# Will this change to a Trainium2 kernel pass its check?

The kernel runs 3 model parts in a row (loftr, wavlm, wan) on the 8 cores of one Trainium2 chip. It is written with Tile and Bass and kept as a source tree under src/, which a build step joins into one file. The check builds it, runs it in the instruction-level simulator with the race detector on, and compares the outputs with a reference. The source before the change passes.

## The change

~~~diff
--- a/src/common/consts.py
+++ b/src/common/consts.py
@@ -14,7 +14,9 @@
     shift = np.eye(P, k=P // 2, dtype=np.float32)
     return np.concatenate([eye, tri, flip, swap, shift], axis=1).astype(ml_dtypes.bfloat16)
 def plan(first, last):
-    return [Buf("consts", (P, len(NAMES) * P), BF16, first, last), Buf("ones", (P, P), BF16, first, last), Buf("half", (P, 1), BF16, first, last), Buf("minus", (1, P), BF16, first, last), Buf("scalars", (P, len(SCALARS)), F32, first, last), Buf("eights", (8, 3, P), F32, first, last)]
+    sizes = {"consts": (P, len(NAMES) * P, BF16), "ones": (P, P, BF16), "half": (P, 1, BF16), "scalars": (P, len(SCALARS), F32)}
+    out = [Buf(name, (rows, cols), dtype, first, last) for name, (rows, cols, dtype) in sizes.items()]
+    return out + [Buf("eights", (8, 3, P), F32, first, last)]
 def eights():
     odd = (np.arange(8) % 2).astype(np.float32)
     return np.stack([np.ones(8, np.float32), 1.0 - odd, odd], axis=1)[:, :, None].repeat(P, axis=2)
@@ -29,8 +31,6 @@
         ones = k.tile("ones")
         k.nc.vector.memset(ones[:], 1.0)
         self.ones = ones[:]
-        k.nc.vector.memset(k.tile("minus")[:], -1.0)
-        self.minus = k.tile("minus")[:]
         k.nc.vector.memset(k.tile("half")[:], 0.5)
         self.half = k.tile("half")[:]
         eight = k.tile("eights")
--- a/src/common/fmnorm.py
+++ b/src/common/fmnorm.py
@@ -36,7 +36,8 @@
     for work in fill[:1]:
         work()
     for s in halves(kt):
-        nc.vector.scalar_tensor_tensor(out=c[:, s, :], in0=across(total[:], kt // 2), scalar=-1.0 / n, in1=x[:, s, :], op0=ALU.mult, op1=ALU.add)
+        mean = across(total[:], kt // 2)
+        nc.vector.scalar_tensor_tensor(out=c[:, s, :], in0=mean, scalar=-1.0 / n, in1=x[:, s, :], op0=ALU.mult, op1=ALU.add)
         nc.scalar.activation(out=sq[:, s, :], in_=c[:, s, :], func=ACT.Square)
     total = feature_sum(k, sq[:], "sqs")
     for work in fill[1:]:
@@ -47,8 +48,9 @@
             nc.vector.tensor_tensor(out=out[:, s, :], in0=c[:, s, :], in1=across(r[:], kt // 2), op=ALU.mult)
         return
     for i in range(kt):
-        nc.vector.scalar_tensor_tensor(out=c[:, i, :], in0=c[:, i, :], scalar=gain[:, i : i + 1], in1=r[:], op0=ALU.mult, op1=ALU.mult)
-        nc.scalar.activation(out=out[i], in_=c[:, i, :], func=ACT.Identity, bias=bias[:, i : i + 1])
+        ci, one = c[:, i, :], slice(i, i + 1)
+        nc.vector.scalar_tensor_tensor(out=ci, in0=ci, scalar=gain[:, one], in1=r[:], op0=ALU.mult, op1=ALU.mult)
+        nc.scalar.activation(out=out[i], in_=ci, func=ACT.Identity, bias=bias[:, one])
     if wide is not None:
         nc.vector.tensor_tensor(out=wide[0], in0=c[:], in1=down(wide[1], t), op=ALU.add)
 
--- a/src/common/matmul.py
+++ b/src/common/matmul.py
@@ -1,7 +1,3 @@
-def accumulate(k, out, pairs):
-    pairs = list(pairs)
-    for i, (lhsT, rhs) in enumerate(pairs):
-        k.nc.tensor.matmul(out, lhsT, rhs, start=i == 0, stop=i == len(pairs) - 1)
 def transpose(k, out, in_):
     n = in_.shape[0]
     k.nc.tensor.transpose(out, in_, k.consts.eye[0:n, 0:n])
--- a/src/wan/attention.py
+++ b/src/wan/attention.py
@@ -1,5 +1,5 @@
 from src.common import attend, qkv, softmax
-from src.common.exchange import gathering, scattering
+from src.common.exchange import scattering
 from src.common.fmnorm import inv_root
 from src.common.kernel import ACT, ALU, F32, P
 from src.common.order import barrier
--- a/src/wan/plan.py
+++ b/src/wan/plan.py
@@ -5,7 +5,7 @@
 from src.common.stream import Load
 from src.common.vectors import whole
 from src.wan.mlp import SPLIT
-from src.wan.config import BLOCKS, D, F, GROUP, HALF, HEADS, KT, MEM, MODS, OWN, PARTS, SENDS, T, TILES, UP, UP_TILES, WIDE
+from src.wan.config import BLOCKS, D, F, GROUP, HALF, HEADS, KT, MEM, MODS, OWN, PARTS, T, TILES, UP, UP_TILES, WIDE
 QKV = 4 * D + WIDE
 def early():
     return [
@@ -70,9 +70,9 @@
 def tail():
     pairs = HEADS // 2
     return [
-        *(Buf(f"n_woA{i}", (D, 8, F // 2), BF16, "n.rope" if i else "w.norm", "n.proj") for i in (0, 1)),
+        *(Buf(f"n_woA{i}", (D, 8, F // 2), BF16, "n.rope", "n.proj") for i in (0, 1)),
         Buf("n_woB", (D, 4, F), BF16, "n.rope", "n.proj"),
-        *(Buf(f"n_wcq{i}", (P, KT, F // BLOCKS), BF16, "n.proj" if i == 2 else "n.rope", "n.query") for i in range(BLOCKS)),
+        *(Buf(f"n_wcq{i}", (P, KT, F // BLOCKS), BF16, "n.proj" if i else "n.rope", "n.query") for i in range(BLOCKS)),
         *(Buf(f"n_wco{i}", (P, KT, F // BLOCKS), BF16, "n.proj", "n.co") for i in range(BLOCKS)),
         Buf("n_res", (P, KT, OWN), F32, "n.proj", "n.proj"),
         Buf("n_x1", (P, KT, OWN), F32, "n.proj", "n.co"),
@@ -92,7 +92,11 @@
         Buf("n_h", (P, KT, OWN), BF16, "n.co", "n.up"),
         Buf("n_y", (P, KT, OWN), BF16, "n.out", "n.out"),
         Buf("n_ysum", (P, KT, OWN), F32, "n.out", "n.out"),
-    ] + fmnorm.plan("n_ln1", HALF, OWN, "w.norm") + fmnorm.plan("n_ln2", KT, OWN, "n.co") + splitmlp.plan(SPLIT, "n.query", "n.co", "n.up", "n.down", "n.out") + [b for j, n in enumerate(PARTS) for b in collect.plan(f"n{j}", OWN, n, "n.down", "n.out")]
+    ] + shared()
+def shared():
+    norms = fmnorm.plan("n_ln1", HALF, OWN, "w.norm") + fmnorm.plan("n_ln2", KT, OWN, "n.co")
+    outputs = [b for j, n in enumerate(PARTS) for b in collect.plan(f"n{j}", OWN, n, "n.down", "n.out")]
+    return norms + splitmlp.plan(SPLIT, "n.query", "n.co", "n.up", "n.down", "n.out") + outputs
 def buffers():
     return early() + attention() + tail() + vectors.plan("n", 104, "l.proj", "w.proj", "n.out")
 def mod_slice(k, group):
--- a/src/wan/project.py
+++ b/src/wan/project.py
@@ -28,5 +28,6 @@
     def narrow(a, ps):
         span = slice(a, a + ps.shape[1])
         return "scalar", [lambda: k.nc.scalar.copy(out=x1b[:, span, :], in_=x1[:, span, :])]
-    tokenmlp.project(k, "n_o", weights, moving, KT, OWN, [scale, add, narrow], [(gated, {0, 1}), (x1, {1, 2}), (x1b, {2}), (res, {1}), (k.tile("n_mod1"), {0})])
+    uses = [(gated, {0, 1}), (x1, {1, 2}), (x1b, {2}), (res, {1}), (k.tile("n_mod1"), {0})]
+    tokenmlp.project(k, "n_o", weights, moving, KT, OWN, [scale, add, narrow], uses)
 
--- a/src/wan/weights.py
+++ b/src/wan/weights.py
@@ -6,7 +6,8 @@
     for i in range(HALF):
         j = i + HALF
         k.nc.scalar.activation(out=tmp[:, i % 2, :], in_=raw[:, j, :], func=ACT.Copy, scale=gain[:, j : j + 1])
-        k.nc.vector.scalar_tensor_tensor(out=eff[:, i, :], in0=raw[:, i, :], scalar=gain[:, i : i + 1], in1=tmp[:, i % 2, :], op0=ALU.mult, op1=ALU.add)
+        other, one = tmp[:, i % 2, :], slice(i, i + 1)
+        k.nc.vector.scalar_tensor_tensor(out=eff[:, i, :], in0=raw[:, i, :], scalar=gain[:, one], in1=other, op0=ALU.mult, op1=ALU.add)
 def biases(k, cols):
     raw, shift, out, gain = k.tile("n_wraw"), k.tile("n_shift"), k.tile("n_bias"), k.tile("n_gain")
     ps = k.spare.tile([P, 4], F32, "qkbias")
--- a/src/wavlm/attention.py
+++ b/src/wavlm/attention.py
@@ -1,6 +1,6 @@
 from src.common import attend, qkv, softmax
 from src.common.kernel import ALU, F32, P
-from src.wavlm.config import BLOCK, D, KT, OWN, SCALE, T, TILES, WIDE
+from src.wavlm.config import BLOCK, D, SCALE, TILES, WIDE
 def project(k, cols):
     h, w, q, kk = qkv.gathered(k, k.tile("w_xT"), k.tile("w_xP")), k.tile("w_wqkv"), k.tile("w_q"), k.tile("w_k")
     def q_out(a, ps):
~~~

## Review

The diff removes the tile minus and accumulate, drops imports, and changes the stages of n_woA0 and n_wcq1 in src/wan/plan.py. This grep asks which lines of src/ still use the removed names, and where the two weight families are loaded and read.

~~~text
$ grep -rnE 'minus|accumulate|gathering|SENDS|n_woA|n_wcq|n_woB|\bOWN\b.*wavlm|class Buf|Buf =' src
src/wan/queries.py:16:    tokenmlp.project(k, "n_cq", *from_blocks(k, "n_wcq", x), KT, OWN, [add, square], [(raw, {0, 1}), (sq, {1}), (cols.cols, {0})])
src/wan/config.py:10:SENDS = 3
src/wan/mlp.py:6:from src.wan.config import GATE2, KT, OWN, PARTS, SENDS, UP_TILES
src/wan/mlp.py:8:SPLIT = Split("n", KT, len(UP_TILES), OWN, SENDS, PARTS)
src/wan/project.py:13:    wa, (wb, ga, gb) = [k.tile(f"n_woA{i}") for i in (0, 1)], (k.tile(n) for n in ("n_woB", "n_gotA", "n_gotS"))
src/wan/plan.py:8:from src.wan.config import BLOCKS, D, F, GROUP, HALF, HEADS, KT, MEM, MODS, OWN, PARTS, SENDS, T, TILES, UP, UP_TILES, WIDE
src/wan/plan.py:73:        *(Buf(f"n_woA{i}", (D, 8, F // 2), BF16, "n.rope" if i else "w.norm", "n.proj") for i in (0, 1)),
src/wan/plan.py:74:        Buf("n_woB", (D, 4, F), BF16, "n.rope", "n.proj"),
src/wan/plan.py:75:        *(Buf(f"n_wcq{i}", (P, KT, F // BLOCKS), BF16, "n.proj" if i == 2 else "n.rope", "n.query") for i in range(BLOCKS)),
src/wan/plan.py:130:        *(Load(f"n_woA{i}", head_columns(i)) for i in (0, 1)),
src/wan/plan.py:131:        Load("n_woB", lambda k, t: headsplit.shared_rows(t[:], k.ins["wan_w_o"], D)),
src/wan/plan.py:132:        *(Load(f"n_wcq{i}", block("wan_w_cq", i)) for i in range(BLOCKS)),
src/wan/memory.py:2:from src.common.exchange import gathering
src/wan/memory.py:35:        gathering(k.tile("n_ckall")[:], k.tile("n_cksum")[:], "R p c -> S (R p) c"),
src/wan/memory.py:36:        gathering(k.tile("n_ck")[:], k.tile("n_ckown")[:], "R p h c -> S p R h c"),
src/wan/memory.py:37:        gathering(k.tile("n_cv")[:], k.tile("n_cvown")[:], "R p c -> S p R c"),
src/wan/attention.py:2:from src.common.exchange import gathering, scattering
src/wan/modulation.py:1:from src.common.exchange import gathering
src/wan/modulation.py:14:    return gathering(k.tile(f"n_mod{group}")[:], own[:], "R p c -> S p R c")
src/common/arena.py:9:class Buf:
src/common/splitmlp.py:3:from src.common.exchange import gathering, scattering
src/common/splitmlp.py:32:    pieces = [gathering(every[i], h[:, i * s.per : (i + 1) * s.per, :], "R p k c -> S p R k c") for i in range(s.sends)]
src/common/consts.py:17:    return [Buf("consts", (P, len(NAMES) * P), BF16, first, last), Buf("ones", (P, P), BF16, first, last), Buf("half", (P, 1), BF16, first, last), Buf("minus", (1, P), BF16, first, last), Buf("scalars", (P, len(SCALARS)), F32, first, last), Buf("eights", (8, 3, P), F32, first, last)]
src/common/consts.py:32:        k.nc.vector.memset(k.tile("minus")[:], -1.0)
src/common/consts.py:33:        self.minus = k.tile("minus")[:]
src/common/matmul.py:1:def accumulate(k, out, pairs):
src/common/exchange.py:7:def gathering(dst, src, pattern):
src/common/exchange.py:34:        return self.together(gathering(dst, src, pattern), bulk=bulk)
~~~

The grep shows minus and accumulate only at their definitions, attention.py importing gathering without another line using it, and SENDS used in src/wan/mlp.py but only imported in src/wan/plan.py. Printed loads stand at lines 130 to 132 of src/wan/plan.py. Which buffers surround n_woA0 and n_wcq1 in src/wan/plan.py?

~~~text
$ cat -n src/wan/plan.py | sed -n '1,80p'
1	from concourse import bass
2	from src.common import attend, collect, fmnorm, headsplit, softmax, splitmlp, vectors
3	from src.common.arena import Buf
4	from src.common.kernel import BF16, F32, P
5	from src.common.stream import Load
6	from src.common.vectors import whole
7	from src.wan.mlp import SPLIT
8	from src.wan.config import BLOCKS, D, F, GROUP, HALF, HEADS, KT, MEM, MODS, OWN, PARTS, SENDS, T, TILES, UP, UP_TILES, WIDE
9	QKV = 4 * D + WIDE
10	def early():
11	    return [
12	        Buf("n_wmod0", (P, KT, MODS[0] * P), BF16, "w.qkv", "w.norm"),
13	        Buf("n_wmod1", (P, KT, MODS[1] * P), BF16, "n.qkv", "n.attn"),
14	        Buf("n_silu", (P, KT), BF16, "w.proj", "n.attn"),
15	        Buf("n_modown0", (P, MODS[0]), F32, "w.proj", "w.norm"),
16	        Buf("n_modown1", (P, MODS[1]), F32, "n.attn", "n.attn"),
17	        Buf("n_mod0", (P, 8, MODS[0]), F32, "w.proj", "n.qkv"),
18	        Buf("n_mod1", (P, 8, MODS[1]), F32, "n.attn", "n.out"),
19	        *(Buf(f"n_modx{i}", (P, KT), F32, "n.proj" if i else "w.norm", "n.out") for i in range(4)),
20	        Buf("n_shift", (P, KT), BF16, "w.norm", "n.qkv"),
21	        Buf("n_mem", (P, KT * P), BF16, "w.proj", "w.mlp"),
22	        Buf("n_memT", (P, KT, P), BF16, "w.mlp", "n.qkv"),
23	        Buf("n_wck", (P, KT, GROUP * D), BF16, "w.proj", "w.mlp"),
24	        Buf("n_wcv", (P, KT, GROUP * D), BF16, "w.norm", "n.qkv"),
25	        Buf("n_bcv", (1, GROUP * D), BF16, "l.proj", "n.qkv"),
26	        Buf("n_bv", (1, WIDE), BF16, "l.proj", "n.qkv"),
27	        Buf("n_vb", (P, WIDE), F32, "w.norm", "n.qkv"),
28	        Buf("n_ckraw", (P, GROUP, P), F32, "w.mlp", "w.mlp"),
29	        Buf("n_cksq", (P, GROUP, P), BF16, "w.mlp", "w.mlp"),
30	        Buf("n_ckown", (P, GROUP, P), BF16, "w.mlp", "n.attn"),
31	        Buf("n_cvown", (P, GROUP * D), BF16, "n.qkv", "n.attn"),
32	        Buf("n_cksum", (1, P), F32, "w.mlp", "n.attn"),
33	        Buf("n_ckall", (8, P), F32, "n.qkv", "n.proj"),
34	        Buf("n_ckr", (P, 2, P), F32, "n.proj", "n.proj"),
35	        Buf("n_ck", (P, 8, GROUP, P), BF16, "n.qkv", "n.cross"),
36	        Buf("n_cv", (P, 8, GROUP * D), BF16, "n.qkv", "n.cross"),
37	        Buf("n_trig", (P, 2, TILES, D // 2), BF16, "n.qkv", "n.rope"),
38	        Buf("n_trig2", (P, 2, TILES, D // 2, 2), BF16, "n.rope", "n.rope"),
39	        Buf("n_cos", (P, T), BF16, "n.rope", "n.rope"),
40	        Buf("n_sin", (P, T), BF16, "n.rope", "n.rope"),
41	        Buf("n_wraw", (P, KT, QKV), BF16, "w.proj", "n.qkv"),
42	        Buf("n_wtmp", (P, 2, QKV), F32, "n.qkv", "n.qkv"),
43	        Buf("n_weff", (P, HALF, QKV), BF16, "n.qkv", "n.qkv"),
44	        Buf("n_bias", (P, 4), F32, "w.norm", "n.qkv"),
45	        Buf("n_gain", (P, 4), F32, "w.norm", "n.qkv"),
46	    ]
47	def attention():
48	    b = [
49	        Buf("n_n", (P, HALF, OWN), BF16, "w.norm", "n.qkv"),
50	        Buf("n_nT", (P, 8, HALF, OWN), BF16, "w.norm", "n.qkv"),
51	        Buf("n_nP", (P, HALF, T), BF16, "n.qkv", "n.qkv"),
52	        Buf("n_v", (P, TILES, WIDE + 2), BF16, "n.qkv", "n.attn"),
53	        Buf("n_sums", (1, 2, T), F32, "n.qkv", "n.rope"),
54	        Buf("n_sumall", (8, 2, T), F32, "n.qkv", "n.rope"),
55	        Buf("n_root", (P, T), F32, "n.rope", "n.rope"),
56	        Buf("n_qroot", (P, TILES), F32, "n.rope", "n.attn"),
57	        Buf("n_sendA", (D, T), BF16, "n.attn", "n.proj"),
58	        Buf("n_sendB", (D // 2, T), BF16, "n.attn", "n.proj"),
59	        Buf("n_gotA", (D, 8, OWN), BF16, "n.attn", "n.proj"),
60	        Buf("n_gotB", (D // 2, 8, OWN), BF16, "n.attn", "n.proj"),
61	        Buf("n_gotS", (D, 4, OWN), BF16, "n.proj", "n.proj"),
62	        Buf("n_p0", (P, TILES, T), BF16, "n.attn", "n.attn"),
63	        Buf("n_p1", (P, TILES, T), BF16, "n.attn", "n.attn"),
64	    ]
65	    for i in range(4):
66	        b += [Buf(f"n_sq{i}", (P, T), BF16, "n.qkv", "n.qkv"), Buf(f"n_raw{i}", (P, T), BF16, "n.qkv", "n.rope")]
67	        b += [Buf(f"n_c{i}", (P, T), BF16, "n.rope", "n.rope"), Buf(f"n_s{i}", (P, T), BF16, "n.rope", "n.rope")]
68	        b += [Buf(f"n_qk{i}", (P, T), BF16, "n.rope", "n.attn")]
69	    return b + attend.plan("n", TILES, D, "n.attn") + softmax.plan("n", TILES, T, "n.attn")
70	def tail():
71	    pairs = HEADS // 2
72	    return [
73	        *(Buf(f"n_woA{i}", (D, 8, F // 2), BF16, "n.rope" if i else "w.norm", "n.proj") for i in (0, 1)),
74	        Buf("n_woB", (D, 4, F), BF16, "n.rope", "n.proj"),
75	        *(Buf(f"n_wcq{i}", (P, KT, F // BLOCKS), BF16, "n.proj" if i == 2 else "n.rope", "n.query") for i in range(BLOCKS)),
76	        *(Buf(f"n_wco{i}", (P, KT, F // BLOCKS), BF16, "n.proj", "n.co") for i in range(BLOCKS)),
77	        Buf("n_res", (P, KT, OWN), F32, "n.proj", "n.proj"),
78	        Buf("n_x1", (P, KT, OWN), F32, "n.proj", "n.co"),
79	        Buf("n_gated", (P, KT, OWN), F32, "n.proj", "n.proj"),
80	        Buf("n_x1b", (P, KT, OWN), BF16, "n.proj", "n.query"),
~~~

The same grep lists class Buf in src/common/arena.py, line 9. How does the arena place a Buf from its first and last stage, and does a changed first stage move other buffers?

~~~text
$ cat -n src/common/arena.py | sed -n '1,80p'
1	from dataclasses import dataclass
2	from concourse import bass, mybir
3	from src.common.kernel import BF16, F32
4	BANK_BYTES = 2048
5	MAIN, SPARE = range(0, 6), range(6, 8)
6	SBUF_BYTES = 204 * 1024
7	SIZES = {F32: 4, BF16: 2, mybir.dt.int32: 4}
8	@dataclass
9	class Buf:
10	    name: str
11	    shape: tuple
12	    dtype: object
13	    born: str
14	    dies: str
15	    offset: int = -1
16	    @property
17	    def bytes(self):
18	        n = SIZES[self.dtype]
19	        for d in self.shape[1:]:
20	            n *= d
21	        return (n + 31) // 32 * 32
22	def first_fit(bufs, at):
23	    done = []
24	    for b in bufs:
25	        rivals = [d for d in done if at[d.born] <= at[b.dies] and at[b.born] <= at[d.dies]]
26	        spots = [0] + sorted(d.offset + d.bytes for d in rivals)
27	        b.offset = next(s for s in spots if all(s + b.bytes <= d.offset or d.offset + d.bytes <= s for d in rivals))
28	        done.append(b)
29	    return max(b.offset + b.bytes for b in done)
30	def place(bufs, stages):
31	    at = {s: i for i, s in enumerate(stages)}
32	    assert all(at[b.born] <= at[b.dies] for b in bufs), [b for b in bufs if at[b.born] > at[b.dies]]
33	    area = lambda b: b.bytes * (at[b.dies] - at[b.born] + 1)
34	    keys = [lambda b: -b.bytes, lambda b: -area(b), lambda b: (-(b.bytes // 8192), at[b.born]), lambda b: (-(b.bytes // 8192), -at[b.dies])]
35	    orders = [sorted(bufs, key=key) for key in keys]
36	    best = min(range(len(orders)), key=lambda i: first_fit(orders[i], at))
37	    peak = first_fit(orders[best], at)
38	    assert peak <= SBUF_BYTES, f"the plan needs {peak} bytes"
39	    return peak
40	class Arena:
41	    def __init__(self, k, bufs, stages, stack):
42	        names = [b.name for b in bufs]
43	        assert len(set(names)) == len(names), [n for n in names if names.count(n) > 1]
44	        self.peak = place(bufs, stages)
45	        self.bufs, self.tiles, self.stages, self.now = {b.name: b for b in bufs}, {}, list(stages), 0
46	        self.pool = stack.enter_context(k.tc.tile_pool(name="arena", bufs=1))
47	        self.psum = stack.enter_context(k.tc.tile_pool(name="banks", bufs=1, space=bass.MemoryType.PSUM))
48	    def enter(self, stage):
49	        at = self.stages.index(stage)
50	        assert at >= self.now, f"{stage} comes ahead of {self.stages[self.now]}"
51	        self.now = at
52	    def tile(self, name):
53	        b = self.bufs[name]
54	        assert self.stages.index(b.born) <= self.now <= self.stages.index(b.dies), f"{self.stages[self.now]}: {b}"
55	        if name not in self.tiles:
56	            self.tiles[name] = self.pool.tile(list(b.shape), b.dtype, name=name, tag=name, offset=b.offset)
57	        return self.tiles[name]
58	class Banks:
59	    def __init__(self, arena, banks, label):
60	        self.arena, self.banks, self.label, self.n = arena, list(banks), label, 0
61	    def tile(self, shape, dtype=F32, what="ps"):
62	        bank = self.banks[self.n % len(self.banks)]
63	        self.n += 1
64	        name = f"{self.label}_{what}_{self.n}"
65	        return self.arena.psum.tile(list(shape), dtype, name=name, tag=name, offset=bank * BANK_BYTES)
~~~

Lines 22 to 39 of src/common/arena.py place tiles by stage range and size, so a later first stage lets n_woA0 and n_wcq1 take bytes of other tiles; tile() asserts the stage at line 54. Open hazards: a load issued too early, a load waiting for an old tile's readers, and a blocked load queue. From the Load lines in src/wan/plan.py, what is the order of loads?

~~~text
$ cat -n src/wan/plan.py | sed -n '80,145p'
80	        Buf("n_x1b", (P, KT, OWN), BF16, "n.proj", "n.query"),
81	        Buf("n_cqraw", (P, KT, OWN), F32, "n.proj", "n.cross"),
82	        Buf("n_cqsq", (P, KT, OWN), BF16, "n.proj", "n.cross"),
83	        Buf("n_cqgain", (P, KT), F32, "n.proj", "n.cross"),
84	        Buf("n_cqr", (P, OWN), F32, "n.proj", "n.cross"),
85	        Buf("n_cq", (P, KT, OWN), BF16, "n.proj", "n.cross"),
86	        Buf("n_cmax", (P, pairs), F32, "n.cross", "n.cross"),
87	        Buf("n_csum", (P, pairs), F32, "n.cross", "n.cross"),
88	        Buf("n_cp", (P, pairs, MEM), BF16, "n.cross", "n.cross"),
89	        Buf("n_cpT", (P, pairs, 2, P), BF16, "n.cross", "n.cross"),
90	        Buf("n_cmix", (P, KT, OWN), BF16, "n.cross", "n.co"),
91	        Buf("n_x2", (P, KT, OWN), F32, "n.co", "n.out"),
92	        Buf("n_h", (P, KT, OWN), BF16, "n.co", "n.up"),
93	        Buf("n_y", (P, KT, OWN), BF16, "n.out", "n.out"),
94	        Buf("n_ysum", (P, KT, OWN), F32, "n.out", "n.out"),
95	    ] + fmnorm.plan("n_ln1", HALF, OWN, "w.norm") + fmnorm.plan("n_ln2", KT, OWN, "n.co") + splitmlp.plan(SPLIT, "n.query", "n.co", "n.up", "n.down", "n.out") + [b for j, n in enumerate(PARTS) for b in collect.plan(f"n{j}", OWN, n, "n.down", "n.out")]
96	def buffers():
97	    return early() + attention() + tail() + vectors.plan("n", 104, "l.proj", "w.proj", "n.out")
98	def mod_slice(k, group):
99	    n = MODS[group] * P
100	    return bass.ds(k.pid * n + (2 * F if group else 0), n)
101	def mod_columns(k, tile, group):
102	    return [(tile[:], k.ins["wan_w_mod"][:, mod_slice(k, group)].rearrange("(kt p) c -> p kt c", p=P))]
103	def first_loads():
104	    return [
105	        Load("n_wmod0", lambda k, t: mod_columns(k, t, 0)),
106	    ]
107	def loads():
108	    def rows(name):
109	        return lambda k, t: [(t[:], k.ins[name].rearrange("(kt p) c -> p kt c", p=P))]
110	    def block(name, i):
111	        n = F // BLOCKS
112	        return lambda k, t: [(t[:], k.ins[name].rearrange("(kt p) c -> p kt c", p=P)[:, :, i * n : (i + 1) * n])]
113	    def head_columns(i):
114	        return lambda k, t: headsplit.head_rows(t[:], k.ins["wan_w_o"][:, i * F // 2 : (i + 1) * F // 2], D)
115	    def trig(k, t):
116	        return [(t[:, i], k.ins[f"wan_{c}"].rearrange("(n p) c -> p n c", p=P)) for i, c in enumerate(("cos", "sin"))]
117	    def up_columns(k, t):
118	        k.nc.gpsimd.memset(t[:, :, UP:], 0.0)
119	        return [(t[:, :, 0:UP], k.ins["wan_w_up"].rearrange("(kt p) c -> p kt c", p=P))]
120	    def down_rows(k, t):
121	        k.nc.gpsimd.memset(t[:, len(UP_TILES) - 1, :], 0.0)
122	        return [(t[0:n, i, :], k.ins["wan_w_down"][a : a + n, :]) for i, (a, n) in enumerate(UP_TILES)]
123	    return [
124	        Load("n_trig", trig),
125	        Load("n_mem", lambda k, t: [(t[:], k.ins["wan_mem"][:, :])]),
126	        Load("n_wck", rows("wan_w_ck")),
127	        Load("n_wraw", lambda k, t: headsplit.weight_pieces(k, t, D, *(k.ins[f"wan_w_{c}"] for c in "qkv"))),
128	        Load("n_wcv", rows("wan_w_cv")),
129	        Load("n_wmod1", lambda k, t: mod_columns(k, t, 1)),
130	        *(Load(f"n_woA{i}", head_columns(i)) for i in (0, 1)),
131	        Load("n_woB", lambda k, t: headsplit.shared_rows(t[:], k.ins["wan_w_o"], D)),
132	        *(Load(f"n_wcq{i}", block("wan_w_cq", i)) for i in range(BLOCKS)),
133	        *(Load(f"n_wco{i}", block("wan_w_co", i)) for i in range(BLOCKS)),
134	        Load("n_wup", up_columns),
135	        Load("n_wdn", down_rows),
136	    ]
137	def columns(k):
138	    i = k.ins
139	    parts = [("cond", whole(i["wan_cond"].rearrange("o f -> (o f)")))]
140	    parts += [(c, whole(i[f"wan_{c}"])) for c in ("b_o", "b_cq", "g_cqn", "b_co", "b_down", "b_up", "b_ck", "g_ckn")]
141	    parts += [(f"b_mod{g}", [(0, MODS[g] * P, i["wan_b_mod"][mod_slice(k, g)])]) for g in (0, 1)]
142	    parts += [(c, headsplit.columns(k, i[f"wan_{c}"], D, "q")) for c in ("b_q", "b_k", "g_qn", "g_kn")]
143	    return vectors.Columns(k, "n", parts)
~~~

The Load class is imported from src/common/stream.py at line 5 of src/wan/plan.py, and stages are passed to the Arena by name. Where are stages entered, and the Arena and stream built?

~~~text
$ grep -rnE 'Load\b|Stream|\.enter\(|Arena\(|loads\(|STAGES|stages|prefetch|\.want|\.feed' src
src/wan/plan.py:5:from src.common.stream import Load
src/wan/plan.py:103:def first_loads():
src/wan/plan.py:105:        Load("n_wmod0", lambda k, t: mod_columns(k, t, 0)),
src/wan/plan.py:107:def loads():
src/wan/plan.py:124:        Load("n_trig", trig),
src/wan/plan.py:125:        Load("n_mem", lambda k, t: [(t[:], k.ins["wan_mem"][:, :])]),
src/wan/plan.py:126:        Load("n_wck", rows("wan_w_ck")),
src/wan/plan.py:127:        Load("n_wraw", lambda k, t: headsplit.weight_pieces(k, t, D, *(k.ins[f"wan_w_{c}"] for c in "qkv"))),
src/wan/plan.py:128:        Load("n_wcv", rows("wan_w_cv")),
src/wan/plan.py:129:        Load("n_wmod1", lambda k, t: mod_columns(k, t, 1)),
src/wan/plan.py:130:        *(Load(f"n_woA{i}", head_columns(i)) for i in (0, 1)),
src/wan/plan.py:131:        Load("n_woB", lambda k, t: headsplit.shared_rows(t[:], k.ins["wan_w_o"], D)),
src/wan/plan.py:132:        *(Load(f"n_wcq{i}", block("wan_w_cq", i)) for i in range(BLOCKS)),
src/wan/plan.py:133:        *(Load(f"n_wco{i}", block("wan_w_co", i)) for i in range(BLOCKS)),
src/wan/plan.py:134:        Load("n_wup", up_columns),
src/wan/plan.py:135:        Load("n_wdn", down_rows),
src/wavlm/plan.py:5:from src.common.stream import Load
src/wavlm/plan.py:45:def loads():
src/wavlm/plan.py:47:        Load("w_wqkv", lambda k, t: headsplit.weight_pieces(k, t, D, *(k.ins[f"wavlm_w_{c}"] for c in "qkv"))),
src/wavlm/plan.py:48:        Load("w_hankel", hankel),
src/wavlm/plan.py:49:        Load("w_wo", lambda k, t: headsplit.head_rows(t[0:D], k.ins["wavlm_w_o"], D) + headsplit.half_rows(t[D:WIDE], k.ins["wavlm_w_o"], D)),
src/wavlm/plan.py:52:    return out + [Load("w_wup", rows("wavlm_w_up")), Load("w_wdn", rows("wavlm_w_down"))]
src/schedule.py:8:from src.common.stream import Stream
src/schedule.py:32:STAGES = ["first", "start", "l.norm", "l.qkv", "l.attn", "l.proj", "l.mlp"]
src/schedule.py:33:STAGES += ["w.qkv", "w.attn", "w.proj", "w.mlp", "w.norm"]
src/schedule.py:34:STAGES += ["n.qkv", "n.rope", "n.attn", "n.proj", "n.query", "n.cross", "n.co", "n.up", "n.down", "n.out"]
src/schedule.py:39:        k.arena = Arena(k, bufs, STAGES, stack)
src/schedule.py:41:        k.stream = Stream(k, l_plan.loads() + w_plan.loads() + n_plan.first_loads() + n_plan.loads())
src/schedule.py:59:    k.arena.enter("l.attn")
src/schedule.py:78:    k.arena.enter("w.qkv")
src/schedule.py:85:    k.arena.enter("w.attn")
src/schedule.py:106:    k.arena.enter("n.qkv")
src/common/arena.py:30:def place(bufs, stages):
src/common/arena.py:31:    at = {s: i for i, s in enumerate(stages)}
src/common/arena.py:41:    def __init__(self, k, bufs, stages, stack):
src/common/arena.py:44:        self.peak = place(bufs, stages)
src/common/arena.py:45:        self.bufs, self.tiles, self.stages, self.now = {b.name: b for b in bufs}, {}, list(stages), 0
src/common/arena.py:49:        at = self.stages.index(stage)
src/common/arena.py:50:        assert at >= self.now, f"{stage} comes ahead of {self.stages[self.now]}"
src/common/arena.py:54:        assert self.stages.index(b.born) <= self.now <= self.stages.index(b.dies), f"{self.stages[self.now]}: {b}"
(53 lines in all)
~~~

The loads of src/wan/plan.py run n_wmod1, n_woA0, n_woA1, n_woB, n_wcq0 onward, then n_wco and n_wup, and src/schedule.py line 41 joins them into one Stream. Following the Load import: how does Stream decide what to issue, on which queue, and does it look at the first stage of a Buf?

~~~text
$ cat -n src/common/stream.py | sed -n '1,50p'
1	from dataclasses import dataclass
2	from concourse import bass, mybir
3	DEPTH = 5
4	@dataclass
5	class Load:
6	    name: str
7	    pieces: object
8	    queue: str = "sync"
9	class Stream:
10	    def __init__(self, k, loads):
11	        self.k, self.loads, self.count = k, loads, 0
12	        self.todo = {load.name for load in loads}
13	        self.ring = [k.tc.alloc_semaphore(f"stream{i}") for i in range(DEPTH)]
14	    def at(self, stage, gate=None):
15	        for load in self.loads:
16	            if self.k.arena.bufs[load.name].born == stage:
17	                self.issue(load, gate)
18	                gate = None
19	    def small(self, name, pieces, queue="sync"):
20	        self.section(name, self.k.tile(name), pieces, self.k.tc.alloc_semaphore(name), None, queue)
21	    def check(self):
22	        assert not self.todo, f"loads never issued: {sorted(self.todo)}"
23	    def issue(self, load, gate=None):
24	        self.todo.remove(load.name)
25	        tile = self.k.tile(load.name)
26	        self.section(load.name, tile, list(load.pieces(self.k, tile)), self.ring[self.count % DEPTH], gate, load.queue)
27	        self.count += 1
28	    def section(self, name, tile, pieces, sem, gate, queue):
29	        with self.k.tc.tile_critical(name=f"load_{name}", done={(sem, 16 * len(pieces)): [tile[:]]}) as section:
30	            if gate is not None:
31	                info = mybir.DependencyInfo(mybir.DependencyClass.Sync, mybir.DependencyReason.DATA)
32	                self.k.tc.add_manual_dep(section, (gate.ins if isinstance(gate, bass.BassInstruction) else gate).name, info, reason="queue policy")
33	            for dst, src in pieces:
34	                engine = "sync" if src.regs_read() else queue
35	                getattr(self.k.nc, engine).dma_start(out=dst, in_=src).then_inc(sem, 16)
~~~

The STAGES lines 32 to 34 of src/schedule.py put w.norm, n.qkv, n.rope, n.attn, n.proj in this order, so n_woA0 starts two stages later and n_wcq1 starts two later, at n.proj. Which stages in src/schedule.py call the stream, and what do n.qkv to n.query run in between?

~~~text
$ cat -n src/schedule.py | sed -n '76,155p'
76	def wavlm(k):
77	    barrier(k)
78	    k.arena.enter("w.qkv")
79	    cols = k.w_cols.turn()
80	    k.stream.at("w.qkv", k.sent)
81	    w_project.residual(k, cols)
82	    w_attention.bias_tiles(k)
83	    warm(k, 13, flat(k.tile("l_y"), 384))
84	    w_attention.project(k, cols)
85	    k.arena.enter("w.attn")
86	    sent = w_attention.run(k)
87	    enter(k, "w.proj", sent)
88	    n_modulation.silu(k, k.n_cols.turn())
89	    tables(k)
90	    early = n_modulation.make(k, k.n_cols, 0)
91	    warm(k, 11, flat(k.tile("w_send")))
92	    sent = w_project.run(k, cols, early, fill=[lambda: warm(k, 5), lambda: warm(k, 8)])
93	    enter(k, "w.mlp", sent)
94	    n_memory.turn(k)
95	    n_memory.keys(k, k.n_cols)
96	    warm(k, 8, flat(k.tile("w_h"), 384))
97	    sent = w_mlp.run(k, cols)
98	    enter(k, "w.norm", sent)
99	    w_mlp.norm(k, cols, fill=[lambda: warm(k, 5), lambda: warm(k, 6)])
100	    n_modulation.derive_first(k)
101	    barrier(k)
102	    n_entry.first_norm(k, fill=[lambda: warm(k, 4), lambda: warm(k, 4)])
103	def wan(k):
104	    cols = k.n_cols
105	    barrier(k)
106	    k.arena.enter("n.qkv")
107	    n_weights.effective(k)
108	    n_weights.biases(k, cols)
109	    n_memory.values(k)
110	    n_memory.share(k)
111	    barrier(k)
112	    sent = n_attention.project(k)
113	    enter(k, "n.rope", sent)
114	    n_rope.tables(k)
115	    n_rope.products(k)
116	    warm(k, 6)
117	    n_attention.normalize(k)
118	    enter(k, "n.attn")
119	    sent = n_attention.run(k, lambda: n_modulation.make(k, cols, 1))
120	    enter(k, "n.proj", sent)
121	    warm(k, 8)
122	    n_modulation.derive_others(k, cols)
123	    n_entry.residual(k)
124	    n_memory.scale(k)
125	    barrier(k)
126	    l_output.output(k)
127	    w_output.output(k)
128	    barrier(k)
129	    n_project.run(k)
130	    warm(k, 7)
131	    enter(k, "n.query", k.mark)
132	    n_queries.run(k, cols, fill=lambda: warm(k, 3))
133	    enter(k, "n.cross")
134	    n_cross.run(k)
135	    enter(k, "n.co")
136	    n_output.run(k, cols, fill=[lambda: warm(k, 5), lambda: warm(k, 8)])
137	    enter(k, "n.up")
138	    l_output.store_output(k)
139	    w_output.store_output(k)
140	    k.index_on_scalar()
141	    warm(k, 36, flat(k.tile("n_h")))
142	    splitmlp.up(k, n_mlp.SPLIT, cols["b_up"])
143	    n_mlp.last_residual(k)
144	    enter(k, "n.down")
145	    splitmlp.down(k, n_mlp.SPLIT)
146	    enter(k, "n.out")
147	    n_mlp.finish(k)
~~~

Stream.at issues the loads born at one stage, on five ring semaphores taken by count (stream.py lines 13, 15 and 26), so n_woA0, now issued behind n_trig and n_wmod1, changes position in the ring, while n_wcq1, still issued right after n_wcq0, does not. Hazard: a semaphore shared by two unfinished loads. In which lines of lib does tile_critical treat its done argument?

~~~text
$ grep -rnE 'tile_critical|done_sem|done:|done=|\bdone\b' lib/concourse
(library or docs, not printed)
~~~

Line 106 of src/schedule.py enters n.qkv on the arena with no stream call beside it, and lines 77 to 113 carry several barriers. In which lines does the tree call stream.at, define enter and barrier, or set BLOCKS, and with what gate?

~~~text
$ grep -rnE 'stream\.|def enter|def barrier|BLOCKS|HALF =|^F =|^D =|, F =|HALF, |strict_bb|tile_critical|k\.mark' src
src/wan/queries.py:4:from src.wan.config import BLOCKS, EPS, F, KT, OWN, SCALE
src/wan/queries.py:6:    blocks, per = [k.tile(f"{name}{i}") for i in range(BLOCKS)], KT // BLOCKS
src/wan/config.py:3:KT, HALF, TILES, WIDE = F // P, F // P // 2, T // P, D + D // 2
src/wan/config.py:12:BLOCKS = 3
src/wan/plan.py:8:from src.wan.config import BLOCKS, D, F, GROUP, HALF, HEADS, KT, MEM, MODS, OWN, PARTS, SENDS, T, TILES, UP, UP_TILES, WIDE
src/wan/plan.py:43:        Buf("n_weff", (P, HALF, QKV), BF16, "n.qkv", "n.qkv"),
src/wan/plan.py:49:        Buf("n_n", (P, HALF, OWN), BF16, "w.norm", "n.qkv"),
src/wan/plan.py:50:        Buf("n_nT", (P, 8, HALF, OWN), BF16, "w.norm", "n.qkv"),
src/wan/plan.py:51:        Buf("n_nP", (P, HALF, T), BF16, "n.qkv", "n.qkv"),
src/wan/plan.py:75:        *(Buf(f"n_wcq{i}", (P, KT, F // BLOCKS), BF16, "n.proj" if i == 2 else "n.rope", "n.query") for i in range(BLOCKS)),
src/wan/plan.py:76:        *(Buf(f"n_wco{i}", (P, KT, F // BLOCKS), BF16, "n.proj", "n.co") for i in range(BLOCKS)),
src/wan/plan.py:95:    ] + fmnorm.plan("n_ln1", HALF, OWN, "w.norm") + fmnorm.plan("n_ln2", KT, OWN, "n.co") + splitmlp.plan(SPLIT, "n.query", "n.co", "n.up", "n.down", "n.out") + [b for j, n in enumerate(PARTS) for b in collect.plan(f"n{j}", OWN, n, "n.down", "n.out")]
src/wan/plan.py:111:        n = F // BLOCKS
src/wan/plan.py:132:        *(Load(f"n_wcq{i}", block("wan_w_cq", i)) for i in range(BLOCKS)),
src/wan/plan.py:133:        *(Load(f"n_wco{i}", block("wan_w_co", i)) for i in range(BLOCKS)),
src/wan/attention.py:10:    k.stream.at("n.qkv", k.mark)
src/wan/weights.py:2:from src.wan.config import D, HALF, KT, SCALE, WIDE
src/wan/entry.py:4:from src.wan.config import EPS, HALF, OWN
src/wan/entry.py:13:        span = slice(half * HALF, (half + 1) * HALF)
src/schedule.py:46:        k.stream.check()
src/schedule.py:48:    k.stream.at("first")
src/schedule.py:66:    k.stream.small("n_bcv", [(k.tile("n_bcv")[:], k.ins["wan_b_cv"].rearrange("(o n) -> o n", o=1))])
src/schedule.py:80:    k.stream.at("w.qkv", k.sent)
src/schedule.py:131:    enter(k, "n.query", k.mark)
src/common/arena.py:48:    def enter(self, stage):
src/common/stream.py:29:        with self.k.tc.tile_critical(name=f"load_{name}", done={(sem, 16 * len(pieces)): [tile[:]]}) as section:
src/common/order.py:2:def barrier(k):
src/common/order.py:4:def enter(k, stage, gate=None):
src/common/order.py:7:    k.stream.at(stage, gate)
src/common/vectors.py:24:        k.stream.small(f"{layer}_rows", loads, queue)
src/common/headsplit.py:22:    k.stream.small(name, [(tile[0:1, at : at + n], piece.rearrange("(o n) -> o n", o=1)) for at, n, piece in columns(k, src, d, "v")])
src/common/qkv.py:8:    k.mark = k.nc.vector.tensor_copy(out=copy[:].rearrange("p k (r c) -> p k r c", c=c), in_=h[:].rearrange("p r k c -> p k r c"))
src/common/pipeline.py:32:        with self.k.tc.tile_critical(name=name, done=done) as self.k.mark:
~~~

Attention.py line 10 issues n.qkv and order.py line 7 the stages entered by enter; BLOCKS is 3, so the n.proj stage goes from four loads to five. The lib grep points to tile_rust.pyi lines 849 to 854. How does done treat a semaphore that an earlier unfinished load also uses?

~~~text
$ cat -n lib/concourse/tile_rust.pyi | sed -n '815,894p'
(library or docs, not printed)
~~~

The src grep points to src/common/order.py lines 2 to 7 for barrier and enter. What do barrier and enter do in full there, in particular what orders the loads of the stage against engine work of the stage before?

~~~text
$ grep -rnE . src/common/order.py
1:from src.common.kernel import F32, P
2:def barrier(k):
3:    k.tc.no_sync_barrier()
4:def enter(k, stage, gate=None):
5:    barrier(k)
6:    k.arena.enter(stage)
7:    k.stream.at(stage, gate)
8:def tables(k, name="natural_log_exp_and_others"):
9:    barrier(k)
10:    k.nc.scalar.preload_act_table_set(name)
11:    barrier(k)
12:def warm(k, n, behind=None):
13:    barrier(k)
14:    for i in range(n):
15:        pulse(k, None if i else behind)
16:    barrier(k)
17:def pulse(k, behind=None):
18:    rhs = k.consts.table if behind is None else behind
19:    ps = k.spare.tile([P, rhs.shape[1]], F32, "idle")
20:    k.nc.tensor.matmul(ps[:], k.consts.ones[0 : rhs.shape[0], :], rhs, start=True, stop=True)
21:def flat(tile, n=512):
22:    view = tile[:]
23:    if len(view.shape) == 3:
24:        view = view.rearrange("p a b -> p (a b)")
25:    return view[:, 0:n]
~~~

The stub names done but not its treatment of a shared semaphore; order.py line 3 shows a barrier that keeps order only, without waits. Reissuing a ring semaphore while n_woA0 is unread stays open. What do the pages in docs say about done=, an outside wait, a reused semaphore and its earlier increments?

~~~text
$ grep -rnE 'done=|done`|reuse.{0,40}semaphore|semaphore.{0,60}(reuse|again|earlier|shared)|two criticals|same semaphore' docs
(library or docs, not printed)
~~~

The docs lines answer the last question in part: 02-tile.md line 147 says that values of done count from the entry of the section and that sections can share a semaphore; how mixed increments are kept apart was not shown. The peak of the new layout, the use of KT, OWN and T in src/wavlm/attention.py, and writes by other cores into moved tiles stay open and are weighed as such. Does the changed kernel pass the check?

## Verdict

1. The change drops minus, accumulate and some imports. The grep over src/ shows no other line with minus or accumulate, and none using gathering in src/wan/attention.py. Whether src/wavlm/attention.py uses KT, OWN or T was not read: open. The other edits name subexpressions.
2. n_woA0 is born at n.rope instead of w.norm, n_wcq1 at n.proj instead of n.rope. Stream.at (stream.py 15-17) issues by born, so the load moves with the placement and the assert at arena.py 54 holds. Both come no later than their stages of use, n.proj and n.query.
3. Memory: place (arena.py 30-39) separates tiles whose stage ranges meet. The ranges only shrink, but first fit can still yield another peak; against 204 KiB this is open, likely fine. Waits for earlier tenants likely come from Tile, as barrier gives order only (order.py 3). Writes by other cores into moved tiles were not read: open.
4. Ring: counting from n_wcv as 0, old loads are n_woA0 1, n_trig 2, n_wmod1 3; new are n_trig 1, n_wmod1 2, n_woA0 3. From n_woA1 at 4 the numbers agree. With DEPTH 5, n_wcq2 at 8 now shares with n_woA0 at 3, both unread before n_project. Before, n_wco0 at 9 shared with n_woA1 at 4 likewise. The docs permit sharing; the mechanism was not seen.
5. The ring weighs most. It likely holds, and no cycle was found in the lines read: passes.

Forecast: passes.

## The check

~~~text
tile_stack_loftr_wavlm_wan.py: 46 modules, 1707 lines
Relative error of output 0 in the simulator: 2.915e-03
Relative error of output 1 in the simulator: 8.286e-03
Relative error of output 2 in the simulator: 7.934e-03
1 passed
~~~

## What the pass rests on

The check passed, which closes the build-time peak and name questions of the review for this kernel, but shows no reason. The safety likely rests on the layout keeping n_wcq1, born at n.proj, off n_woA0, still unread then. What do the docs say of two pool tiles with offset= whose bytes overlap while the older still has readers to come?

~~~text
$ grep -rnE 'offset=|overlap.{0,60}tile|tile.{0,60}overlap|tile slot|released tile|waits? for.{0,30}release' docs/trainium-docs/programming-models/02-tile.md
(library or docs, not printed)
~~~

Line 13 of src/wan/project.py, printed by the first grep, fetches n_woA0, n_woA1 and n_woB for n_project.run, entered at line 129 of src/schedule.py after the n.proj loads. Where in that file does the matmul chain read n_woA0, and which tiles does it fetch around it?

~~~text
$ cat -n src/wan/project.py | sed -n '1,32p'
1	from src.common import tokenmlp
2	from src.common.fmnorm import down
3	from src.common.kernel import ALU, F32, P
4	from src.wan.config import D, GATE1, KT, OWN
5	from src.wan.modulation import mod
6	def join_halves(k):
7	    got, out, h = k.tile("n_gotB"), k.tile("n_gotS"), D // 2
8	    ps = k.banks.tile([P, 4, OWN], F32, "join")
9	    k.nc.tensor.matmul(ps[:], k.consts.eye[0:h, :], got[:, 0::2, :], start=True, stop=False)
10	    k.nc.tensor.matmul(ps[:], k.consts.shift[0:h, :], got[:, 1::2, :], start=False, stop=True)
11	    k.nc.vector.tensor_copy(out=out[:], in_=ps[:])
12	def run(k):
13	    wa, (wb, ga, gb) = [k.tile(f"n_woA{i}") for i in (0, 1)], (k.tile(n) for n in ("n_woB", "n_gotA", "n_gotS"))
14	    x1, res, gate = k.tile("n_x1"), k.tile("n_res"), mod(k, GATE1)
15	    join_halves(k)
16	    half = KT // 2
17	    def weights(n):
18	        own = [tokenmlp.cols(wa[n // half], r, n % half) for r in range(8)]
19	        return own + [tokenmlp.cols(wb, j, n) for j in range(4)]
20	    moving = [ga[:, r, :] for r in range(8)] + [gb[:, j, :] for j in range(4)]
21	    x1b, gated = k.tile("n_x1b"), k.tile("n_gated")
22	    def scale(a, ps):
23	        span = slice(a, a + ps.shape[1])
24	        return "vector", [lambda: k.nc.vector.tensor_tensor(out=gated[:, span, :], in0=ps[:], in1=down(gate[:, span], OWN), op=ALU.mult)]
25	    def add(a, ps):
26	        span = slice(a, a + ps.shape[1])
27	        return "vector", [lambda: k.nc.vector.tensor_tensor(out=x1[:, span, :], in0=gated[:, span, :], in1=res[:, span, :], op=ALU.add)]
28	    def narrow(a, ps):
29	        span = slice(a, a + ps.shape[1])
30	        return "scalar", [lambda: k.nc.scalar.copy(out=x1b[:, span, :], in_=x1[:, span, :])]
31	    uses = [(gated, {0, 1}), (x1, {1, 2}), (x1b, {2}), (res, {1}), (k.tile("n_mod1"), {0})]
32	    tokenmlp.project(k, "n_o", weights, moving, KT, OWN, [scale, add, narrow], uses)
~~~

Line 48 of 02-tile.md answers: offset tiles may overlap, and the first write of the newer waits for the last use of the older. Lines 13 and 18 of src/wan/project.py take n_woA0 as weights after the n.proj loads. What does the check print when n_wcq1 is placed on the bytes of n_woA0?

The rivals test of first_fit (arena.py 25 to 27) keeps n_wcq1, now born at n.proj, off n_woA0, which dies there. Loads of n.proj are traced in enter, before n_project.run takes n_woA0 as weights. On the same bytes, the load of n_wcq1 must wait for the last use of n_woA0 in that projection, while the order-only barriers of src/common/order.py and src/schedule.py keep the load ahead of the projection. The two likely wait on each other, so the scheduler should report a deadlock over tile releases at the build.

~~~diff
--- a/src/common/arena.py
+++ b/src/common/arena.py
@@ -43,6 +43,7 @@
         assert len(set(names)) == len(names), [n for n in names if names.count(n) > 1]
         self.peak = place(bufs, stages)
         self.bufs, self.tiles, self.stages, self.now = {b.name: b for b in bufs}, {}, list(stages), 0
+        self.bufs["n_wcq1"].offset = self.bufs["n_woA0"].offset
         self.pool = stack.enter_context(k.tc.tile_pool(name="arena", bufs=1))
         self.psum = stack.enter_context(k.tc.tile_pool(name="banks", bufs=1, space=bass.MemoryType.PSUM))
     def enter(self, stage):
~~~

Likely a deadlock at the build: Tile's scheduler should report that the load of n_wcq1 waits for n_woA0 to be released. The simulator should not start.

~~~text
tile_stack_loftr_wavlm_wan.py: 46 modules, 1708 lines
E   concourse.bass_interp.DeadlockException: Deadlock detected!
E   Tile n_wcq1_2372 (needed by I-5432, InstRemoteWaitInc from src/common/stream.py:29) is waiting for a slot of tag 'n_wcq1' (without tag= or offset=, a tile's tag is its name) of pool 'arena' (bufs=1); live tiles on the bytes of that tag's free slots: n_woA0_2021.
E   If tiles on the same bytes must be live at the same time, give one of them other bytes, for example with offset= or a larger ring window.
Core 0 deadlocked waiting for tile slot n_wcq1_2372 (space=SB, bytes=1572864, tag=Some("n_wcq1_arena_97")) in I-5432
(cores stuck: [0]; every core's waits and its program are in check.log)
1 failed
~~~

## Why

The change moves the first stage of n_woA0 to n.rope and of n_wcq1 to n.proj in src/wan/plan.py. The stage ranges of both tiles include n.proj, so first_fit in src/common/arena.py keeps them on separate bytes, and the changed kernel passed. With n_wcq1 forced onto the offset of n_woA0, Tile's scheduler stopped the build: the load of n_wcq1, traced ahead of n_project.run, waited for a slot whose bytes held the live n_woA0. That run bears out the separate bytes for this pair; no run isolates the ring semaphores, the other moved offsets or writes by other cores. In these runs, the kernel held with n_woA0 and n_wcq1, whose ranges both include n.proj, on separate bytes, and failed at the build when they shared an offset.

Read before the verdict: src/wan/plan.py:1-80, src/common/arena.py:1-80, src/wan/plan.py:80-145, src/common/stream.py:1-50, src/schedule.py:76-155, lib/concourse/tile_rust.pyi:815-894.
